# Will this change to a Trainium2 kernel pass its check?

The kernel runs 3 model parts in a row (pe, gru, lumina) on the 8 cores of one Trainium2 chip. It is written with Tile and Bass and kept as a source tree under src/, which a build step joins into one file. The check builds it, runs it in the instruction-level simulator with the race detector on, and compares the outputs with a reference. The source before the change passes.

## The change

~~~diff
--- a/src/common/norm.py
+++ b/src/common/norm.py
@@ -12,13 +12,15 @@
     k.act.after(k.act, m)
     m = k.act.mark(nc.scalar.activation(out=rstd, in_=ln, func=ACT.Exp, scale=-0.5))
     return m
-def feature_norm(k, x, x_mark, parts, c, sq, ln, rstd, chunks, n, width, eps, banks, out, gain, bias, free=None):
+def feature_norm(k, x, x_mark, parts, c, sq, ln, rstd, chunks, n, width, eps, banks, out, gain, bias, idle=None):
     nc, sb = k.nc, k.sb
     total = sums(k, parts, banks[0], n)
     mean = sb.bank(banks[0])[:, 0:n].unsqueeze(1).broadcast_to([P, chunks, n])
     k.dve.after(k.pe, total)
     k.dve.after(k.dve, x_mark)
     centred = k.dve.mark(nc.vector.scalar_tensor_tensor(out=c, in0=mean, scalar=-1.0 / width, in1=x, op0=ALU.mult, op1=ALU.add))
+    if idle:
+        idle(0)
     k.act.after(k.dve, centred)
     half = chunks // 2
     squares = []
@@ -26,13 +28,13 @@
         m = k.act.mark(nc.scalar.activation(out=sq[:, a:b], in_=c[:, a:b], func=ACT.Square))
         squares += [(sq[:, i], k.act, m) for i in range(a, b)]
     total = sums(k, squares, banks[1], n)
+    if idle:
+        idle(1)
     m = root(k, banks[1], n, total, width, eps, ln, rstd)
     k.dve.after(k.act, m)
     k.dve.after(k.dve, centred)
     m = k.dve.mark(nc.vector.tensor_mul(c, c, rstd.unsqueeze(1).broadcast_to([P, chunks, n])))
     k.dve.after(k.dve, m)
-    if free:
-        k.dve.after(*free)
     for i in range(chunks):
         inst = nc.vector.tensor_scalar(out=out[:, i], in0=c[:, i], scalar1=gain(i), scalar2=bias(i), op0=ALU.mult, op1=ALU.add)
     return k.dve.mark(inst)
--- a/src/common/vectors.py
+++ b/src/common/vectors.py
@@ -46,16 +46,13 @@
         at = COL[name][0]
         for i, src in enumerate((a, b)):
             batch.load(engine, k.sb.v_rows[at : at + 1, 64 * i : 64 * i + 64], ins[src][:].rearrange("(r p) -> r p", r=1))
-def turn(k, batch, bank, free):
+def turn(k, batch, bank):
     nc, sb = k.nc, k.sb
     n = N_ALL
     ps = sb.bank_bf(bank)[:, 0:n]
     batch.done(k.pe)
-    k.pe.after(*free)
-    m = k.pe.mark(nc.tensor.transpose(ps, sb.v_rows[0:n, :], sb.k_ident[0:n, 0:n]))
-    k.dve.after(k.pe, m)
-    m = k.dve.mark(nc.vector.tensor_copy(sb.v_cols[:, 0:n], ps))
-    k.dve.after(k.dve, m)
-    nc.vector.tensor_mul(sb.v_bols[:, :], col(k, "pe_b_o", 0, 8), col(k, "pe_ls_a", 0, 8))
-    return k.dve.mark(nc.vector.tensor_mul(sb.v_bdls[:, :], col(k, "pe_b_down", 0, 8), col(k, "pe_ls_m", 0, 8)))
+    k.act.after(k.pe, k.pe.mark(nc.tensor.transpose(ps, sb.v_rows[0:n, :], sb.k_ident[0:n, 0:n])))
+    k.pool.after(k.act, k.act.mark(nc.scalar.copy(sb.v_cols[:, 0:n], ps)))
+    nc.gpsimd.tensor_mul(sb.v_bols[:, :], col(k, "pe_b_o", 0, 8), col(k, "pe_ls_a", 0, 8))
+    return k.pool.chain(nc.gpsimd.tensor_mul(sb.v_bdls[:, :], col(k, "pe_b_down", 0, 8), col(k, "pe_ls_m", 0, 8)))
 
--- a/src/lumina/layer.py
+++ b/src/lumina/layer.py
@@ -4,23 +4,17 @@
     for key, out, in_ in load.projection_weights(k):
         k.stream.push(key, out, in_, [(k.pe, k.up_done[7])])
 def prefetch_late(k):
-    for key, out, in_ in (*load.mod_weights(k), *load.mlp_weights(k)):
+    for key, out, in_ in load.mlp_weights(k):
         k.stream.push(key, out, in_, [(k.pe, k.down_done)])
 class Beside:
     def __init__(self, k):
-        self.k, self.mark = k, None
-        self.silu = mod.condition(k)
-        self.batch, self.angles = enter.load_angles(k), None
-    def part(self, first, count):
-        self.mark = mod.columns(self.k, self.silu, first, count)
-        if first + count == 9:
-            mod.send(self.k, self.mark)
+        self.k, self.batch, self.angles = k, enter.load_angles(k), None
     def turn_angles(self, first):
         self.angles = enter.tables(self.k, self.batch, first)
         self.k.pe.after(self.k.act, self.angles)
     def calls(self, first):
         free = []
-        return [lambda: free.extend(first()), lambda: self.turn_angles(free)] + [lambda i=i: self.part(3 * i, 3) for i in range(3)]
+        return [lambda: free.extend(first()), lambda: self.turn_angles(free)]
 def heads(k, early, angles, x, y1):
     sb = k.sb
     y1.send(k, 0, 64, sb.g_y1[0:64, 0], (k.act, early()))
--- a/src/lumina/load.py
+++ b/src/lumina/load.py
@@ -9,8 +9,9 @@
     loads.append(("l_w_o1", sb.l_w_o[0:64, 1], ins["lumina_w_o"][128:192, :]))
     return loads
 def mod_weights(k):
-    src = rows(k, "lumina_w_mod")
-    return [(f"l_mod{i}", k.sb.l_w_mod[:, :, 384 * i : 384 * i + 384], src[:, :, 384 * i : 384 * i + 384]) for i in range(3)]
+    sb, src = k.sb, rows(k, "lumina_w_mod")
+    parts = ((sb.l_w_mod1, 768, 256), (sb.l_w_mod0, 0, 768), (sb.l_w_mod2, 1024, 128))
+    return [(f"l_mod{i}", dst[:, :, :], src[:, :, at : at + n]) for i, (dst, at, n) in enumerate(parts)]
 def mlp_weights(k):
     sb = k.sb
     return [(n, dst, rows(k, src)) for n, dst, src in (
--- a/src/lumina/mod.py
+++ b/src/lumina/mod.py
@@ -1,25 +1,30 @@
 from src.common import vectors
-from src.common.names import ACT, ALU, P
+from src.common.names import ACT, P
 from src.lumina.config import GAIN_A, GAIN_M, KC
 BANK = 7
 def vector(k, which, c=0, count=1):
     at = KC * which + c
     return k.sb.l_mod[:, :, :].rearrange("p r j -> p (r j)")[:, at : at + count]
-def condition(k):
+def condition(k, cols):
     nc, sb = k.nc, k.sb
     cond = vectors.col(k, "lumina_cond", 0, KC)
-    k.dve.after(k.act, k.act.mark(nc.scalar.activation(out=sb.l_th[:, :], in_=cond, func=ACT.Tanh, scale=0.5)))
-    k.dve.chain(nc.vector.scalar_tensor_tensor(out=sb.l_th[:, :], in0=sb.l_th[:, :], scalar=1.0, in1=cond, op0=ALU.add, op1=ALU.mult))
-    return k.dve.mark(nc.vector.tensor_scalar_mul(sb.l_silu[:, :], sb.l_th[:, :], 0.5))
+    k.act.after(*cols)
+    k.pool.after(*cols)
+    k.pool.after(k.act, k.act.mark(nc.scalar.activation(out=sb.l_th[:, :], in_=cond, func=ACT.Tanh, scale=0.5)))
+    k.pool.chain(nc.gpsimd.tensor_mul(sb.l_c0[:, :], sb.l_th[:, :], cond))
+    k.pool.chain(nc.gpsimd.tensor_add(sb.l_c0[:, :], sb.l_c0[:, :], cond))
+    return k.pool.mark(nc.gpsimd.tensor_scalar_mul(sb.l_silu[:, :], sb.l_c0[:, :], 0.5))
+def chunk(k, j, silu):
+    nc, sb = k.nc, k.sb
+    w, key, at = (sb.l_w_mod0, "l_mod1", j) if j < 6 else (sb.l_w_mod1, "l_mod0", j - 6) if j < 8 else (sb.l_w_mod2, "l_mod2", 0)
+    k.pe.after(k.pool, silu)
+    k.stream.wait(k.pe, key)
+    for c in range(KC):
+        inst = nc.tensor.matmul(sb.bank(BANK)[:, j : j + 1], lhsT=w[:, c, at * P : (at + 1) * P], rhs=sb.l_silu[:, c : c + 1], start=(c == 0), stop=(c == KC - 1))
+    return inst
 def columns(k, silu, first, count):
-    nc, sb = k.nc, k.sb
-    ps = sb.bank(BANK)
-    k.pe.after(k.dve, silu)
     for j in range(first, first + count):
-        if j % 3 == 0:
-            k.stream.wait(k.pe, f"l_mod{j // 3}")
-        for c in range(KC):
-            inst = nc.tensor.matmul(ps[:, j : j + 1], lhsT=sb.l_w_mod[:, c, j * P : (j + 1) * P], rhs=sb.l_silu[:, c : c + 1], start=(c == 0), stop=(c == KC - 1))
+        inst = chunk(k, j, silu)
     return k.pe.mark(inst)
 def send(k, mark):
     nc, sb = k.nc, k.sb
--- a/src/lumina/plan.py
+++ b/src/lumina/plan.py
@@ -6,16 +6,19 @@
 ROWS = (
     ("l_w_qkv", W0, (P, 12, 576), BF, "down", "l_qkv"),
     ("l_w_o", W0 + 13824, (P, 2, 1536), BF, "down", "l_wo"),
-    ("l_w_mod", W0 + 19968, (P, 12, 1152), BF, "gru", "gru"),
+    ("l_w_mod0", A0 + 29184, (P, 12, 768), BF, "wo", "wo"),
+    ("l_w_mod1", 4096, (P, 12, 256), BF, "att", "wo"),
+    ("l_w_mod2", A0 + 20736, (P, 12, 128), BF, "wo", "wo"),
     ("l_w_gate", W0 + 47616, (P, 12, 512), BF, "gru", "l_ff"),
     ("l_w_up", W0 + 59904, (P, 12, 512), BF, "gru", "l_ff"),
     ("l_w_down", W0 + 72192, (P, 4, 1536), BF, "gru", "l_down"),
-    ("l_silu", 3264, (P, 12), BF, "start", "gru"),
+    ("l_silu", 3264, (P, 12), BF, "start", "wo"),
     ("l_modown", 3296, (P, 9), F32, "start", "gru"),
     ("l_mod", 3360, (P, 8, 9), F32, "start", "end"),
     ("l_g1", 3648, (P, 12), F32, "start", "end"),
     ("l_g2", 3712, (P, 12), F32, "start", "end"),
     ("l_th", 3776, (P, 12), F32, "start", "gru"),
+    ("l_c0", 3872, (P, 12), F32, "start", "gru"),
     ("l_n", L0, (P, 768), BF, "l_in", "l_in"),
     ("l_nT", L0 + 1536, (P, 6, 32), BF, "l_in", "l_in"),
     ("l_nall", L0 + 2304, (P, 8, 6, 32), BF, "gru_out", "l_in"),
--- a/src/pe/first.py
+++ b/src/pe/first.py
@@ -43,6 +43,6 @@
         if i is not None:
             marks[i] = project.products(k, p, i, CHUNKS[i], [(k.act, n.copied[t - 1]), (k.dve, scaled)])
             project.raw(k, p, i, CHUNKS[i][3], marks[i])
-    k.norms, p.blank = n, blank(k)
+    k.norms, p.blank, p.last = n, blank(k), marks[2][2]
     return p
 
--- a/src/pe/layer.py
+++ b/src/pe/layer.py
@@ -1,8 +1,11 @@
 from src.common import consts, tables, vectors
 from src.common.lines import Batch
+from src.common.warm import warm
 from src.gru import layer as gru_layer
 from src.lumina import layer as lumina_layer
-from src.pe import attention, first, load, mlp, output
+from src.lumina import load as lumina_load
+from src.lumina import mod
+from src.pe import attention, first, load, mlp, output, project
 from src.pe.config import TILES
 class Loads:
     def __init__(self, k):
@@ -31,10 +34,22 @@
     load.own_rows(k, loads.own)
     for key, out, in_ in load.down_weights(k)[4:]:
         k.stream.push(key, out, in_, [(k.dve, k.norms.rows[TILES - 1])])
+    for key, out, in_ in lumina_load.mod_weights(k)[:1]:
+        k.stream.push(key, out, in_, [(k.pe, projected.last)])
+    k.cols = vectors.turn(k, loads.late, project.BANK_SPARE)
+    silu = mod.condition(k, (k.pool, k.cols))
     s = attention.run(k, projected)
-    cols = vectors.turn(k, loads.late, 0, s.max_ring.read[s.max_ring.count - 2])
     x_mark = output.own_transposed(k, loads.own, (2, 3), (s.max_ring.read[s.max_ring.count - 1],) * 2)
-    h2 = output.run(k, x_mark, s)
+    for key, out, in_ in lumina_load.mod_weights(k)[1:]:
+        k.stream.push(key, out, in_, [(k.dve, x_mark)])
+    def idle(i):
+        if i == 0:
+            k.pe.after(k.dve, s.divided[2, 1])
+            k.mod = mod.columns(k, silu, 0, 9)
+        else:
+            warm(k, 6, 8)
+            mod.send(k, k.mod)
+    h2 = output.run(k, x_mark, s, idle)
     tables.use(k, tables.GELU)
     act, x2_mark = mlp.up(k, h2)
     tables.use(k, tables.GATES)
--- a/src/pe/output.py
+++ b/src/pe/output.py
@@ -16,10 +16,11 @@
         k.dve.after(k.pe, k.pe.mark(inst))
         mark = k.dve.mark(nc.vector.tensor_copy(sb.pe_xT[:, 4 * half : 4 * half + 4], ps))
     return mark
-def run(k, x_mark, attention):
+def run(k, x_mark, attention, idle):
     nc, sb = k.nc, k.sb
     bias = sb.v_bols[:, :].unsqueeze(2).broadcast_to([P, KC, OWN])
     k.dve.after(k.dve, x_mark)
+    k.dve.after(k.pool, k.cols)
     for h in range(2):
         k.dve.after(k.pe, attention.weighed[2, 9, h])
     added = k.dve.mark(nc.vector.tensor_tensor(out=sb.pe_x2[:, :, :], in0=sb.pe_xT[:, :, :], in1=bias, op=ALU.add))
@@ -44,6 +45,6 @@
     k.wo_done = k.pe.n
     return norm.feature_norm(
         k, sb.pe_x2[:, :, :], read[KC - 1], parts, sb.pe_c[:, :, :], sb.pe_sq[:, :, :], sb.pe_rstd[:, 1], sb.pe_rstd[:, 0], KC, OWN, WIDTH,
-        sb.k_eps[:, 0:1], BANKS_NORM, sb.pe_h2[:, :, :], lambda i: vectors.col(k, "pe_g_m", i), lambda i: vectors.col(k, "pe_b_m", i),
+        sb.k_eps[:, 0:1], BANKS_NORM, sb.pe_h2[:, :, :], lambda i: vectors.col(k, "pe_g_m", i), lambda i: vectors.col(k, "pe_b_m", i), idle,
     )
 
~~~

## Review

The diff moves lumina's mod weights into l_w_mod0, l_w_mod1 and l_w_mod2, and runs vectors.turn, mod.condition, mod.columns and mod.send much earlier. Which lines of src/ use the mod calls, the Beside class, v_cols and k.cols?

~~~text
$ grep -rnE 'mod\.(condition|columns|send)|mod_weights|Beside|beside|prefetch_late|v_cols|v_bols|v_bdls|k\.cols|vectors\.turn|turn\(|feature_norm|l_w_mod|BANK_SPARE|def warm|warm\(' src
src/pe/first.py:22:    norm.turn(k, n, 0, (0, 1), project.BANK_SPARE, 10)
src/pe/first.py:30:            norm.turn(k, n, t - 1, (0, 1), project.BANK_SPARE, IDLE.get(t - 1, 0))
src/pe/first.py:40:            project.turn(k, p, i, CHUNKS[i], tables.copied[5], k.dve if i == 2 else k.pool)
src/pe/norm.py:30:def turn(k, s, t, banks, spare, idle):
src/pe/norm.py:33:    warm(k, spare, idle)
src/pe/output.py:21:    bias = sb.v_bols[:, :].unsqueeze(2).broadcast_to([P, KC, OWN])
src/pe/output.py:45:    return norm.feature_norm(
src/pe/layer.py:35:    cols = vectors.turn(k, loads.late, 0, s.max_ring.read[s.max_ring.count - 2])
src/pe/mlp.py:23:    bias = sb.v_bdls[:, :].unsqueeze(2).broadcast_to([P, KC, OWN])
src/pe/project.py:4:BANK_Q, BANK_K, BANKS_TURN, BANK_V, BANK_SPARE = 2, 3, (4, 5), 6, 7
src/pe/project.py:61:def turn(k, s, i, chunk, tables, adder):
src/pe/attention.py:26:def weigh(k, s, j, beside):
src/pe/attention.py:31:    scored, beside = {}, list(beside)
src/pe/attention.py:38:        if beside:
src/pe/attention.py:39:            beside.pop(0)()
src/pe/attention.py:45:    for rest in beside:
src/gru/state.py:14:def turn(k, s, ready):
src/gru/steps.py:72:    g.turned[0], g.heads[0], g.tails[0] = state.turn(k, 0, [])
src/gru/steps.py:89:        g.turned[s + 1], g.heads[s + 1], g.tails[s + 1] = state.turn(k, s + 1, [(k.dve, ready)])
src/schedule.py:13:        lumina.prefetch_late(k)
src/schedule.py:14:        beside = lumina.Beside(k)
src/schedule.py:20:        g, late, early = gru.run(k, entry, beside.calls(rows_of_y0))
src/schedule.py:26:        lumina.heads(k, early, beside.angles, x, y1)
src/common/norm.py:15:def feature_norm(k, x, x_mark, parts, c, sq, ln, rstd, chunks, n, width, eps, banks, out, gain, bias, free=None):
src/common/warm.py:1:def warm(k, bank, count):
src/common/vectors.py:17:    ("v_cols", 2048, (P, P), F32, "start", "end"),
src/common/vectors.py:18:    ("v_bols", 2560, (P, 8), F32, "start", "end"),
src/common/vectors.py:19:    ("v_bdls", 2592, (P, 8), F32, "start", "end"),
src/common/vectors.py:31:    return k.sb.v_cols[:, at + i : at + i + count]
src/common/vectors.py:49:def turn(k, batch, bank, free):
src/common/vectors.py:57:    m = k.dve.mark(nc.vector.tensor_copy(sb.v_cols[:, 0:n], ps))
src/common/vectors.py:59:    nc.vector.tensor_mul(sb.v_bols[:, :], col(k, "pe_b_o", 0, 8), col(k, "pe_ls_a", 0, 8))
src/common/vectors.py:60:    return k.dve.mark(nc.vector.tensor_mul(sb.v_bdls[:, :], col(k, "pe_b_down", 0, 8), col(k, "pe_ls_m", 0, 8)))
src/lumina/output.py:34:    h2 = norm.feature_norm(
src/lumina/layer.py:6:def prefetch_late(k):
src/lumina/layer.py:7:    for key, out, in_ in (*load.mod_weights(k), *load.mlp_weights(k)):
src/lumina/layer.py:9:class Beside:
src/lumina/layer.py:12:        self.silu = mod.condition(k)
src/lumina/layer.py:15:        self.mark = mod.columns(self.k, self.silu, first, count)
src/lumina/layer.py:17:            mod.send(self.k, self.mark)
(48 lines in all)
~~~

The grep listed the callers: feature_norm in src/pe/output.py line 45 and src/lumina/output.py line 34, and the v_bdls reader in src/pe/mlp.py line 23. The diff places l_w_mod0 at A0 plus 29184, l_w_mod1 at byte 4096 and l_w_mod2 at A0 plus 20736, in src/lumina/plan.py. Which tiles and phases does that file show around the rows?

~~~text
$ cat -n src/lumina/plan.py | sed -n '1,60p'
1	from src.common.names import BF, F32, P
2	from src.pe.plan import A0
3	W0 = 68608
4	V0 = 4096
5	L0, L1 = A0, A0 + 29184 + 18048
6	ROWS = (
7	    ("l_w_qkv", W0, (P, 12, 576), BF, "down", "l_qkv"),
8	    ("l_w_o", W0 + 13824, (P, 2, 1536), BF, "down", "l_wo"),
9	    ("l_w_mod", W0 + 19968, (P, 12, 1152), BF, "gru", "gru"),
10	    ("l_w_gate", W0 + 47616, (P, 12, 512), BF, "gru", "l_ff"),
11	    ("l_w_up", W0 + 59904, (P, 12, 512), BF, "gru", "l_ff"),
12	    ("l_w_down", W0 + 72192, (P, 4, 1536), BF, "gru", "l_down"),
13	    ("l_silu", 3264, (P, 12), BF, "start", "gru"),
14	    ("l_modown", 3296, (P, 9), F32, "start", "gru"),
15	    ("l_mod", 3360, (P, 8, 9), F32, "start", "end"),
16	    ("l_g1", 3648, (P, 12), F32, "start", "end"),
17	    ("l_g2", 3712, (P, 12), F32, "start", "end"),
18	    ("l_th", 3776, (P, 12), F32, "start", "gru"),
19	    ("l_n", L0, (P, 768), BF, "l_in", "l_in"),
20	    ("l_nT", L0 + 1536, (P, 6, 32), BF, "l_in", "l_in"),
21	    ("l_nall", L0 + 2304, (P, 8, 6, 32), BF, "gru_out", "l_in"),
22	    ("l_xT", L1, (P, 6, 32), BF, "l_in", "l_wo"),
23	    ("l_angx", W0 + 84480, (P, 8, 2, 32, 2), BF, "gru", "gru"),
24	    ("l_angn", W0 + 86528, (P, 2, 2, 32), BF, "gru", "gru"),
25	    ("l_cosT", W0 + 86784, (P, 256), BF, "gru", "l_qkv"),
26	    ("l_sinT", W0 + 87296, (P, 256), BF, "gru", "l_qkv"),
27	    ("l_recv", V0, (P, 8, 384), BF, "l_in", "l_down"),
28	    ("l_h2all", V0 + 6144, (P, 8, 12, 32), BF, "l_in", "l_ff"),
29	    ("l_hT", V0 + 12288, (P, 12, 256), BF, "l_in", "l_qkv"),
30	    ("l_sq", V0 + 18432, (P, 3, 256), BF, "l_qkv", "l_qkv"),
31	    ("l_rs", V0 + 19968, (P, 3, 256), F32, "l_qkv", "l_qkv"),
32	    ("l_ln", V0 + 23040, (P, 3, 256), F32, "l_qkv", "l_qkv"),
33	    ("l_qg", V0 + 26112, (P, 3, 256), BF, "l_qkv", "l_qkv"),
34	    ("l_t1", V0 + 27648, (P, 3, 256), BF, "l_qkv", "l_qkv"),
35	    ("l_t2", V0 + 29184, (P, 3, 256), BF, "l_qkv", "l_qkv"),
36	    ("l_qa", V0 + 30720, (P, 3, 256), BF, "l_in", "l_att"),
37	    ("l_ka", V0 + 32256, (P, 3, 256), BF, "l_in", "l_att"),
38	    ("l_va", V0 + 33792, (P, 2, 3, 128), BF, "l_in", "l_att"),
39	    ("l_PT", V0 + 35328, (P, 3, 2, 256), BF, "l_att", "l_att"),
40	    ("l_lnr", V0 + 38400, (P, 2, 256), F32, "l_att", "l_att"),
41	    ("l_rl", V0 + 40448, (P, 2, 256), F32, "l_att", "l_att"),
42	    ("l_m2", V0 + 42496, (P, 6), F32, "l_att", "l_att"),
43	    ("l_mix", V0 + 42528, (P, 2, 256), BF, "l_att", "l_wo"),
44	    ("l_send", V0 + 43552, (P, 8, 12, 32), BF, "l_wo", "l_down"),
45	    ("l_x2", V0 + 18432, (P, 12, 32), F32, "l_wo", "l_down"),
46	    ("l_x2b", V0 + 19968, (P, 12, 32), BF, "l_wo", "l_wo"),
47	    ("l_c", V0 + 20736, (P, 12, 32), F32, "l_wo", "l_wo"),
48	    ("l_sq2", V0 + 22272, (P, 12, 32), BF, "l_wo", "l_wo"),
49	    ("l_rstd", V0 + 23040, (P, 2, 32), F32, "l_wo", "l_wo"),
50	    ("l_h2", V0 + 23296, (P, 12, 32), BF, "l_wo", "l_wo"),
51	    ("l_hid", V0 + 24064, (P, 4, 256), BF, "l_ff", "l_down"),
52	    ("l_sg", V0 + 26112, (P, 2, 256), F32, "l_ff", "l_ff"),
53	    ("l_c2", V0 + 28160, (P, 12, 32), F32, "l_down", "l_down"),
54	    ("l_y", V0 + 29696, (P, 12, 32), BF, "l_down", "end"),
55	    ("l_yn", V0 + 30464, (32, 1536), BF, "l_down", "end"),
56	)
57	HEADS_USE = (
58	    "k_mats", "k_eps", "k_minus", "v_cols", "pe_y0", "g_w_o", "g_hC", "g_b_o", "g_y1", "l_mod", "l_g1", "l_g2", "l_nall", "l_hT", "l_cosT", "l_sinT",
59	    "l_sq", "l_rs", "l_ln", "l_qg", "l_t1", "l_t2", "l_qa", "l_ka", "l_va", "l_PT", "l_lnr", "l_rl", "l_m2", "l_mix", "l_send", "l_recv", "l_w_qkv",
60	    "l_w_o",
~~~

The diff's rows in src/lumina/plan.py use the phases "att" and "wo", which belong likely to the pe layer, and the grep listed src/pe/layer.py. Which pe tiles lie where, in bytes and phases, in the pe plan, src/pe/plan.py?

~~~text
$ cat -n src/pe/plan.py | sed -n '1,75p'
1	from src.common.names import BF, F32, P
2	W_QKV, W_O, W_UP, W_DN, A0 = 4096, 10240, 26624, 92160, 157696
3	X_TILES = W_DN + 45056
4	DN_HEAD = 16
5	ROWS = (
6	    ("w_qkv", W_QKV, (P, 3, 8, P), BF, "start", "qkv"),
7	    ("w_o", W_O, (P, 8, 1024), BF, "start", "wo"),
8	    ("w_up", W_UP, (P, 8, 8, 512), BF, "start", "up"),
9	    ("w_dn", W_DN, (P, DN_HEAD, 1024), BF, "start", "down"),
10	    ("w_dn_tail", W_DN + DN_HEAD * 2048, (P, 32 - DN_HEAD, 1024), BF, "att", "down"),
11	    ("pe_x", X_TILES, (P, 10, 1024), BF, "start", "qkv"),
12	    ("pe_hT", A0, (P, 8, 1280), BF, "start", "qkv"),
13	    ("pe_hn", W_DN + 32768, (P, 4, 1024), BF, "start", "qkv"),
14	    ("pe_qb", A0 + 24576, (P, 2, 512), BF, "start", "qkv"),
15	    ("pe_t1", A0 + 26624, (P, 2, 512), BF, "start", "qkv"),
16	    ("pe_t2", W_DN + 40960, (P, 2, 512), BF, "start", "qkv"),
17	    ("pe_cvb", A0 + 28672, (P, P), F32, "start", "qkv"),
18	    ("pe_qa", A0 + 29184, (P, 2, 1280), BF, "start", "att"),
19	    ("pe_ka", A0 + 34304, (P, 2, 1280), BF, "start", "att"),
20	    ("pe_va", A0 + 39424, (P, 10, 256), BF, "start", "att"),
21	    ("pe_cosT", A0 + 44544, (P, 1280), BF, "start", "qkv"),
22	    ("pe_sinT", A0 + 47104, (P, 1280), BF, "start", "qkv"),
23	    ("pe_mixall", A0 + 49664, (P, 8, 160), BF, "start", "wo"),
24	    ("v_bqkv", A0 + 53504, (1, 3, P), BF, "start", "qkv"),
25	    ("pe_angn", A0 + 52224, (P, 2, 10, 32), BF, "start", "qkv"),
26	    ("pe_angx", W_DN + 43008, (P, 8, 2, 32, 2), BF, "start", "qkv"),
27	    ("pe_PT0", A0, (P, 10, 512), BF, "att", "att"),
28	    ("pe_PT1", A0 + 10240, (P, 10, 512), BF, "att", "att"),
29	    ("pe_m2", A0 + 20480, (P, 2, 8, 2), F32, "att", "att"),
30	    ("pe_m1", A0 + 20608, (P, 2, 8), F32, "att", "att"),
31	    ("pe_ln", A0 + 20672, (P, 512), F32, "att", "att"),
32	    ("pe_rl", A0 + 22720, (P, 512), F32, "att", "att"),
33	    ("pe_mix", A0 + 24768, (P, 8, 160), BF, "att", "wo"),
34	    ("pe_xo", A0 + 44544, (P, 2, 1024), BF, "att", "att"),
35	    ("pe_xT", A0 + 52224, (P, 8, 160), BF, "att", "wo"),
36	    ("pe_x2", A0, (P, 8, 160), F32, "wo", "down"),
37	    ("pe_x2b", A0 + 5120, (P, 8, 160), BF, "wo", "wo"),
38	    ("pe_c", A0 + 7680, (P, 8, 160), F32, "wo", "wo"),
39	    ("pe_sq", A0 + 12800, (P, 8, 160), BF, "wo", "wo"),
40	    ("pe_h2", A0 + 15360, (P, 8, 160), BF, "wo", "up"),
41	    ("pe_rstd", A0 + 17920, (P, 2, 160), F32, "wo", "wo"),
42	    ("pe_hid", A0 + 29184, (P, 32, 160), BF, "up", "down"),
43	    ("pe_y0", A0 + 19200, (P, 8, 160), BF, "down", "gru_out"),
44	    ("pe_y0n", A0 + 21760, (P, 2, 1024), BF, "down", "gru"),
45	)
~~~

By the two plans l_w_mod0 covers pe_qa, pe_ka, pe_va and the start of pe_xo, l_w_mod2 covers the end of pe_ln and the start of pe_rl, and l_w_mod1 sits on w_qkv. The diff gates the loads of l_w_mod0 and l_w_mod2 on own_transposed's x_mark. In src/pe/output.py, which engines and banks do own_transposed and run use, and which banks does feature_norm take?

~~~text
$ cat -n src/pe/output.py | sed -n '1,50p'
1	from src.common import norm, vectors
2	from src.common.names import ALU, P
3	from src.pe.config import EPS, KC, OWN, WIDTH
4	BANKS = (0, 1, 2, 3)
5	BANKS_NORM = (4, 5)
6	def own_transposed(k, batch, banks, free):
7	    nc, sb = k.nc, k.sb
8	    batch.done(k.pe)
9	    for half in range(2):
10	        ps = sb.bank_bf(banks[half])[:, 0 : 4 * OWN].rearrange("p (k t) -> p k t", k=4)
11	        k.pe.after(*free[half])
12	        for i in range(4):
13	            c = 4 * half + i
14	            nc.tensor.transpose(ps[:, i, 0:P], sb.pe_xo[:, 0, c * P : (c + 1) * P], sb.k_ident[:, :])
15	            inst = nc.tensor.transpose(ps[:, i, P:OWN], sb.pe_xo[0:32, 1, c * P : (c + 1) * P], sb.k_ident[0:32, 0:32])
16	        k.dve.after(k.pe, k.pe.mark(inst))
17	        mark = k.dve.mark(nc.vector.tensor_copy(sb.pe_xT[:, 4 * half : 4 * half + 4], ps))
18	    return mark
19	def run(k, x_mark, attention):
20	    nc, sb = k.nc, k.sb
21	    bias = sb.v_bols[:, :].unsqueeze(2).broadcast_to([P, KC, OWN])
22	    k.dve.after(k.dve, x_mark)
23	    for h in range(2):
24	        k.dve.after(k.pe, attention.weighed[2, 9, h])
25	    added = k.dve.mark(nc.vector.tensor_tensor(out=sb.pe_x2[:, :, :], in0=sb.pe_xT[:, :, :], in1=bias, op=ALU.add))
26	    for j in range(3):
27	        k.x.arrived(k.pe, f"mix{j}")
28	    for i in range(2):
29	        k.stream.wait(k.pe, f"w_o{i}")
30	    k.pe.after(k.dve, x_mark)
31	    read, parts = {}, []
32	    for m in range(KC):
33	        ps = sb.bank(BANKS[m % 4])[:, 0:OWN]
34	        k.pe.after(k.dve, read.get(m - 4))
35	        for r in range(KC):
36	            inst = nc.tensor.matmul(ps, lhsT=sb.w_o[:, r, m * P : (m + 1) * P], rhs=sb.pe_mixall[:, r], start=(r == 0), stop=(r == KC - 1))
37	        k.dve.after(k.pe, k.pe.mark(inst))
38	        k.dve.after(k.dve, added)
39	        read[m] = k.dve.mark(
40	            nc.vector.scalar_tensor_tensor(out=sb.pe_x2[:, m], in0=ps, scalar=vectors.col(k, "pe_ls_a", m), in1=sb.pe_x2[:, m], op0=ALU.mult, op1=ALU.add)
41	        )
42	        k.act.after(k.dve, read[m])
43	        parts.append((sb.pe_x2b[:, m], k.act, k.act.mark(nc.scalar.copy(sb.pe_x2b[:, m], sb.pe_x2[:, m]))))
44	    k.wo_done = k.pe.n
45	    return norm.feature_norm(
46	        k, sb.pe_x2[:, :, :], read[KC - 1], parts, sb.pe_c[:, :, :], sb.pe_sq[:, :, :], sb.pe_rstd[:, 1], sb.pe_rstd[:, 0], KC, OWN, WIDTH,
47	        sb.k_eps[:, 0:1], BANKS_NORM, sb.pe_h2[:, :, :], lambda i: vectors.col(k, "pe_g_m", i), lambda i: vectors.col(k, "pe_b_m", i),
48	    )
~~~

Among the open hazards here are the bytes under l_w_mod0 and l_w_mod2, and bank 7, which the diff lets turn and the mod columns use. In src/pe/attention.py, which engines read pe_va and pe_rl last, what sets divided, weighed and max_ring, and which banks does attention take?

~~~text
$ cat -n src/pe/attention.py | sed -n '1,80p'
1	from src.common import softmax, tables
2	from src.common.names import AXIS, P
3	from src.pe.config import CHUNKS, SCALE, TILES
4	PIECES = ((0, 640), (640, 640))
5	BANKS_MAX, BANKS_SCORE, BANKS_OUT = (0, 2), (4, 5), (6, 7)
6	class State:
7	    def __init__(self):
8	        self.max_ring, self.score_ring = softmax.Pass(BANKS_MAX), softmax.Pass(BANKS_SCORE)
9	        self.rows, self.max_done, self.weighed, self.divided = {}, {}, {}, {}
10	def max_units(k, s, j):
11	    sb, nc = k.sb, k.nc
12	    _, _, t0, n, _, _ = CHUNKS[j]
13	    tiles = n // P
14	    def unit(h, t, i):
15	        q = sb.pe_qa[:, h, t0 + t * P : t0 + (t + 1) * P]
16	        k0, width = PIECES[i]
17	        softmax.max_unit(k, s.max_ring, q, sb.pe_ka[:, h], k0, width, sb.pe_m2[:, j % 2, h * 4 + t, i : i + 1])
18	    def finish():
19	        k.dve.after(*s.max_ring.read[s.max_ring.count - 1])
20	        for h in range(2):
21	            m = sb.pe_m1[:, j % 2, 4 * h : 4 * h + tiles]
22	            mark = k.dve.mark(nc.vector.reduce_max(out=m, in_=sb.pe_m2[:, j % 2, 4 * h : 4 * h + tiles], axis=AXIS.X))
23	            s.rows[j, h] = softmax.max_rows(k, m, mark, tiles, s.max_ring, sb.pe_qa[64:65, h, t0 : t0 + n])
24	    units = [lambda h=h, t=t, i=i: unit(h, t, i) for h in range(2) for t in range(tiles) for i in range(2)]
25	    return units + [finish]
26	def weigh(k, s, j, beside):
27	    sb, nc = k.sb, k.nc
28	    _, _, t0, n, each, own = CHUNKS[j]
29	    probs = (sb.pe_PT0, sb.pe_PT1)
30	    units = [(t, h) for t in range(TILES) for h in range(2)]
31	    scored, beside = {}, list(beside)
32	    for i in range(len(units) + 2):
33	        if i < len(units):
34	            t, h = units[i]
35	            k.pe.after(k.act, s.rows[j, h])
36	            free = (k.pe, s.weighed.get((j - 1, t, h)))
37	            scored[i] = softmax.score_unit(k, s.score_ring, sb.pe_qa[:, h, t0 : t0 + n], sb.pe_ka[:, h, t * P : (t + 1) * P], n, SCALE, probs[h][:, t, 0:n], free)
38	        if beside:
39	            beside.pop(0)()
40	        if i >= 2:
41	            t, h = units[i - 2]
42	            if t == 0:
43	                k.pe.after(k.dve, s.divided.get((j - 1, h)))
44	            s.weighed[j, t, h] = softmax.value_unit(k, sb.bank(BANKS_OUT[h])[:, 0:n], sb.pe_va[:, t, h * P : h * P + P], probs[h][:, t, 0:n], scored[i - 2], t == 0, t == TILES - 1)
45	    for rest in beside:
46	        rest()
47	    last = TILES - 1
48	    outs = [(BANKS_OUT[h], s.weighed[j, last, h], h == 1) for h in range(2)]
49	    inverse = softmax.inverse_sums(k, outs, n, sb.pe_ln, sb.pe_rl, (k.dve, s.divided.get((j - 1, 1))))
50	    k.dve.after(k.act, inverse)
51	    for h in range(2):
52	        mine = slice(64 * h, 64 * h + 64)
53	        k.dve.after(k.pe, s.weighed[j, last, h])
54	        src = sb.bank(BANKS_OUT[h])[mine, 0:n].rearrange("p (c w) -> p c w", w=each)
55	        rec = sb.pe_rl[mine, 0:n].rearrange("p (c w) -> p c w", w=each)
56	        s.divided[j, h] = k.dve.mark(nc.vector.tensor_mul(sb.pe_mix[mine, :, own : own + each], src, rec))
57	    k.pool.after(k.dve, s.divided[j, 1])
58	    k.x.scatter(f"mix{j}", sb.pe_mixall[:, :, own : own + each], sb.pe_mix[:, :, own : own + each])
59	def run(k, p):
60	    s = State()
61	    last = len(CHUNKS) - 1
62	    for i in range(len(CHUNKS)):
63	        for which in range(2):
64	            k.pe.after(p.turns[i, which].adder, p.turns[i, which].done)
65	    k.pe.after(k.dve, p.values[last])
66	    k.pe.after(k.pool, p.blank)
67	    tables.use(k, tables.ATTENTION)
68	    for unit in max_units(k, s, 0):
69	        unit()
70	    for j in range(len(CHUNKS)):
71	        weigh(k, s, j, max_units(k, s, j + 1) if j + 1 < len(CHUNKS) else ())
72	    return s
~~~

In attention.py, DVE's divided is the last reader of pe_rl and stands before own_transposed's x_mark on DVE, and PE reads pe_va before the transposes; those bytes look guarded. BANKS_OUT holds 6 and 7, so bank 7 is now also mod's, and mod.send's read must end before later users. Which banks, waits and tiles does src/pe/mlp.py take?

~~~text
$ cat -n src/pe/mlp.py | sed -n '1,60p'
1	from src.common import vectors
2	from src.common.names import ACT, ALU, P
3	from src.pe.config import HIDDEN, KC, OWN
4	from src.pe.plan import DN_HEAD
5	HC = HIDDEN // P
6	BANKS = (0, 1, 2, 3, 6, 7, 4, 5)
7	BANKS_ROWS = (4, 7)
8	def up(k, ready):
9	    nc, sb = k.nc, k.sb
10	    act = {}
11	    k.pe.after(k.dve, ready)
12	    for j in range(HC):
13	        ps = sb.bank(BANKS[j % 8])[:, 0:OWN]
14	        if j % 4 == 0:
15	            k.stream.wait(k.pe, f"w_up{j // 4}")
16	        k.pe.after(k.act, act.get(j - 8))
17	        for c in range(KC):
18	            inst = nc.tensor.matmul(ps, lhsT=sb.w_up[:, j // 4, c, (j % 4) * P : (j % 4 + 1) * P], rhs=sb.pe_h2[:, c], start=(c == 0), stop=(c == KC - 1))
19	        k.act.after(k.pe, k.pe.mark(inst))
20	        act[j] = k.act.mark(nc.scalar.activation(out=sb.pe_hid[:, j], in_=ps, func=ACT.Gelu_apprx_tanh, bias=vectors.col(k, "pe_b_up", j), scale=1.0))
21	        if j % 4 == 3:
22	            k.up_done[j // 4] = k.pe.n
23	    bias = sb.v_bdls[:, :].unsqueeze(2).broadcast_to([P, KC, OWN])
24	    k.dve.after(k.dve, ready)
25	    return act, k.dve.mark(nc.vector.tensor_tensor(out=sb.pe_x2[:, :, :], in0=sb.pe_x2[:, :, :], in1=bias, op=ALU.add))
26	def down(k, act, x2_mark, follow):
27	    nc, sb = k.nc, k.sb
28	    y = {}
29	    for m in range(KC):
30	        ps = sb.bank(BANKS[m % 4])[:, 0:OWN]
31	        k.pe.after(k.act, act[24 + m % 4])
32	        k.pe.after(k.dve, y.get(m - 4))
33	        for j in range(HC):
34	            if m == 0:
35	                k.pe.after(k.act, act[j])
36	                if j % 4 == 0:
37	                    k.stream.wait(k.pe, f"w_dn{j // 4}")
38	            w = sb.w_dn[:, j] if j < DN_HEAD else sb.w_dn_tail[:, j - DN_HEAD]
39	            inst = nc.tensor.matmul(ps, lhsT=w[:, m * P : (m + 1) * P], rhs=sb.pe_hid[:, j], start=(j == 0), stop=(j == HC - 1))
40	        k.dve.after(k.pe, k.pe.mark(inst))
41	        k.dve.after(k.dve, x2_mark)
42	        y[m] = k.dve.mark(
43	            nc.vector.scalar_tensor_tensor(out=sb.pe_y0[:, m], in0=ps, scalar=vectors.col(k, "pe_ls_m", m), in1=sb.pe_x2[:, m], op0=ALU.mult, op1=ALU.add)
44	        )
45	        follow(m, y[m])
46	    k.down_done = k.pe.n
47	    return y
48	def rows(k, y):
49	    nc, sb = k.nc, k.sb
50	    a, b = sb.bank_bf(BANKS_ROWS[0]), sb.bank_bf(BANKS_ROWS[1])[0:32]
51	    for m in range(KC):
52	        k.pe.after(k.dve, y[m])
53	        nc.tensor.transpose(a[:, m * P : (m + 1) * P], sb.pe_y0[:, m, 0:P], sb.k_ident[:, :])
54	        inst = nc.tensor.transpose(b[:, m * P : (m + 1) * P], sb.pe_y0[:, m, P:OWN], sb.k_ident[:, :])
55	    turned = k.pe.mark(inst)
56	    k.act.after(k.pe, turned)
57	    k.dve.after(k.pe, turned)
58	    wide = k.act.mark(nc.scalar.copy(sb.pe_y0n[:, 0], a))
59	    return wide, k.dve.mark(nc.vector.tensor_copy(sb.pe_y0n[0:32, 1], b))
~~~

The diff shows send in src/lumina/mod.py, whose new chunk reads l_silu and writes columns 0 to 8 of bank 7. On which engine does send copy bank 7 out, into which tile, through which collective or semaphore, and who collects l_mod afterwards?

~~~text
$ cat -n src/lumina/mod.py | sed -n '1,55p'
1	from src.common import vectors
2	from src.common.names import ACT, ALU, P
3	from src.lumina.config import GAIN_A, GAIN_M, KC
4	BANK = 7
5	def vector(k, which, c=0, count=1):
6	    at = KC * which + c
7	    return k.sb.l_mod[:, :, :].rearrange("p r j -> p (r j)")[:, at : at + count]
8	def condition(k):
9	    nc, sb = k.nc, k.sb
10	    cond = vectors.col(k, "lumina_cond", 0, KC)
11	    k.dve.after(k.act, k.act.mark(nc.scalar.activation(out=sb.l_th[:, :], in_=cond, func=ACT.Tanh, scale=0.5)))
12	    k.dve.chain(nc.vector.scalar_tensor_tensor(out=sb.l_th[:, :], in0=sb.l_th[:, :], scalar=1.0, in1=cond, op0=ALU.add, op1=ALU.mult))
13	    return k.dve.mark(nc.vector.tensor_scalar_mul(sb.l_silu[:, :], sb.l_th[:, :], 0.5))
14	def columns(k, silu, first, count):
15	    nc, sb = k.nc, k.sb
16	    ps = sb.bank(BANK)
17	    k.pe.after(k.dve, silu)
18	    for j in range(first, first + count):
19	        if j % 3 == 0:
20	            k.stream.wait(k.pe, f"l_mod{j // 3}")
21	        for c in range(KC):
22	            inst = nc.tensor.matmul(ps[:, j : j + 1], lhsT=sb.l_w_mod[:, c, j * P : (j + 1) * P], rhs=sb.l_silu[:, c : c + 1], start=(c == 0), stop=(c == KC - 1))
23	    return k.pe.mark(inst)
24	def send(k, mark):
25	    nc, sb = k.nc, k.sb
26	    k.dve.after(k.pe, mark)
27	    k.pool.after(k.dve, k.dve.mark(nc.vector.tensor_add(sb.l_modown[:, :], sb.bank(BANK)[:, 0:9], vectors.col(k, "lumina_b_mod", 0, 9))))
28	    k.x.gather("mod", sb.l_mod[:, :, :], sb.l_modown[:, :])
29	def gains(k):
30	    nc, sb = k.nc, k.sb
31	    k.x.arrived(k.dve, "mod")
32	    nc.vector.tensor_scalar_add(sb.l_g1[:, :], vector(k, GAIN_A, 0, KC), 1.0)
33	    return k.dve.mark(nc.vector.tensor_scalar_add(sb.l_g2[:, :], vector(k, GAIN_M, 0, KC), 1.0))
~~~

DVE's read of bank 7 in send precedes the rstd product and the final DVE mark that mlp.up waits for, so bank 7 closes on those lines. Open: the order of the stream queue, the mod gather's semaphores, chain's return value, the ACT table holding Tanh, the GRU's early tiles under the new bytes. Where are those defined in src/?

~~~text
$ grep -rnE 'class (Stream|Batch|Eng|X|Exch|Queue)|def (push|wait|gather|scatter|arrived|chain|use|max_rows|issue)\b|^(ATTENTION|GELU|GATES|NORM)|ATTENTION *=|PHASES|Tanh|\("(g|s|k|c)_[A-Za-z0-9_]*", [^(]*\([^)]*\), [A-Z0-9]+, "(start|att|wo|qkv|up)"' src
src/gru/steps.py:5:GATES = {"r": slice(0, 1), "z": slice(1, 2), "r n": slice(0, 3, 2), "z n": slice(1, 3)}
src/gru/steps.py:56:    tanh = k.act.mark(nc.scalar.activation(out=sb.g_n[:, :], in_=sb.g_t[:, :], func=ACT.Tanh))
src/common/lines.py:11:    def chain(self, inst):
src/common/lines.py:19:class Batch:
src/common/stream.py:2:class Stream:
src/common/stream.py:8:    def push(self, key, out, in_, free=()):
src/common/stream.py:17:    def wait(self, line, key):
src/common/tables.py:1:ATTENTION = "natural_log_exp_and_others"
src/common/tables.py:2:GELU = "gelu_apprx_tanh_and_others"
src/common/tables.py:3:GATES = "sigmoid_and_others"
src/common/tables.py:5:def use(k, name):
src/common/results.py:11:    def arrived(self, k, line):
src/common/consts.py:5:    ("k_mats", 0, (P, 4, P), BF, "start", "end"),
src/common/consts.py:6:    ("k_minus", 1024, (P, P), F32, "start", "end"),
src/common/consts.py:7:    ("k_neghalf", 3200, (P, 1), F32, "start", "end"),
src/common/consts.py:8:    ("k_eps", 3232, (P, 4), F32, "start", "end"),
src/common/exchange.py:1:class Exchange:
src/common/exchange.py:14:    def gather(self, key, dst, src, behind=None):
src/common/exchange.py:16:    def scatter(self, key, dst, src, behind=None):
src/common/exchange.py:18:    def arrived(self, line, key):
src/common/softmax.py:21:def max_rows(k, m, mark, count, ring, q_row):
src/lumina/mod.py:11:    k.dve.after(k.act, k.act.mark(nc.scalar.activation(out=sb.l_th[:, :], in_=cond, func=ACT.Tanh, scale=0.5)))
~~~

The grep pointed to src/common/exchange.py and src/common/stream.py. A further hazard: the mod gather now leaves in the wo phase, so it no longer proves peers past down, while l_nall at A0 plus 2304 overlaps pe_x2. Does src/lumina/enter.py, which Beside calls for angles, write l_nall remotely, and behind which waits?

~~~text
$ cat -n src/lumina/enter.py | sed -n '1,60p'
1	from src.common import consts, rope
2	from src.common.lines import Batch
3	from src.common.names import ALU, P
4	from src.lumina import load, mod
5	from src.lumina.config import EPS, KC, SHIFT_A, XC
6	BANK_X, BANK_N, BANKS_ANGLES = 5, 6, (4, 7)
7	def turn(k, rows, mark, bank, out, copier):
8	    ps = k.sb.bank_bf(bank)[:, 0 : XC * 32]
9	    k.pe.after(*mark)
10	    for c in range(XC):
11	        inst = k.nc.tensor.transpose(ps[:, c * 32 : (c + 1) * 32], rows[:, c * P : (c + 1) * P], k.sb.k_ident[0:32, 0:32])
12	    copier.after(k.pe, k.pe.mark(inst))
13	    copy = k.nc.scalar.copy if copier is k.act else k.nc.vector.tensor_copy
14	    return copier.mark(copy(out.rearrange("p c t -> p (c t)"), ps))
15	def norm_and_send(k, g, rows_mark):
16	    nc, sb = k.nc, k.sb
17	    y = sb.g_y1[0:32, 1]
18	    k.dve.after(k.act, rows_mark)
19	    for i in range(2):
20	        inst = nc.vector.bn_stats(sb.v_st[0:32, 0, i], y[:, 384 * i : 384 * i + 384])
21	    k.dve.chain(inst)
22	    stats = k.dve.mark(nc.vector.bn_aggr(sb.v_mv[0:32, 0], sb.v_st[0:32, 0].rearrange("p a b -> p (a b)")))
23	    rs = sb.v_rs[0:32, 0:1]
24	    k.pool.after(k.dve, stats)
25	    k.pool.chain(nc.gpsimd.tensor_scalar_add(rs, sb.v_mv[0:32, 0, 1:2], EPS))
26	    root = k.pool.mark(consts.inverse_root(k, rs, 1, 32))
27	    k.dve.after(k.pool, root)
28	    k.dve.after(k.dve, stats)
29	    n = k.dve.mark(nc.vector.tensor_scalar(out=sb.l_n[0:32, :], in0=y, scalar1=sb.v_mv[0:32, 0, 0:1], scalar2=rs, op0=ALU.subtract, op1=ALU.mult))
30	    k.pe.after(k.act, g.heads[6])
31	    k.pe.after(k.dve, g.tails[6])
32	    x = turn(k, y, (k.act, rows_mark), BANK_X, sb.l_xT[:, :, :], k.act)
33	    k.pool.after(k.dve, turn(k, sb.l_n[0:32, :], (k.dve, n), BANK_N, sb.l_nT[:, :, :], k.dve))
34	    k.x.gather("nall", sb.l_nall[:, :, :, :].rearrange("p r c t -> p r (c t)"), sb.l_nT[:, :, :].rearrange("p c t -> p (c t)"), (k.pool, "mod"))
35	    return x
36	def load_angles(k):
37	    batch = Batch(k.tc, "l_angles")
38	    k.pool.after(k.pe, k.down_done)
39	    load.angles(k, batch)
40	    return batch
41	def tables(k, batch, free):
42	    sb = k.sb
43	    for line, mark in free:
44	        k.pe.after(line, mark)
45	    batch.done(k.pool)
46	    tables = rope.Tables(sb.l_angx, BANKS_ANGLES)
47	    for i, out in enumerate((sb.l_cosT, sb.l_sinT)):
48	        tables.add(k, sb.l_angn[:, i], out[:, :].rearrange("p (c s b) -> p s c b", s=2, b=16))
49	    return tables.copied[1]
50	def blank(k):
51	    nc, sb = k.nc, k.sb
52	    nc.vector.memset(sb.l_qa[64:128, :, :], 0.0)
53	    nc.vector.memset(sb.l_ka[64:128, :, :], 1.0)
54	    return k.dve.mark(nc.vector.memset(sb.l_va[:, :, :, :], 1.0))
55	def spread(k, gains):
56	    nc, sb = k.nc, k.sb
57	    k.x.arrived(k.dve, "nall")
58	    k.dve.after(k.dve, gains)
59	    marks = []
60	    for c in range(KC):
~~~

Whether peers are proved ready is decided by the gather and arrived calls that the earlier grep placed at lines 14 and 18 of src/common/exchange.py. Which semaphores, keys, queue engine and 'behind' waits does the Exchange class use?

~~~text
$ cat -n src/common/exchange.py | sed -n '1,50p'
1	class Exchange:
2	    def __init__(self, tc, nc):
3	        self.tc, self.nc = tc, nc
4	        self.left, self.sent = tc.alloc_semaphore("exchange_left"), 0
5	        self.came = {}
6	    def send(self, key, dst, src, behind=None, **pattern):
7	        if behind:
8	            self.arrived(*behind)
9	        sem = self.tc.alloc_semaphore(f"came_{key}")
10	        self.nc.gpsimd.remote_dma_broadcast_einops(dst, src, sem, self.left, **pattern)
11	        self.sent += self.nc.gpsimd.remote_dma_broadcast_local_sem_inc
12	        self.came[key] = (sem, 16)
13	        return self.sent
14	    def gather(self, key, dst, src, behind=None):
15	        return self.send(key, dst, src, behind, repeat="R p f -> S p R f")
16	    def scatter(self, key, dst, src, behind=None):
17	        return self.send(key, dst, src, behind, rearrange="R p S f -> S p R f")
18	    def arrived(self, line, key):
19	        sem, value = self.came[key]
20	        if line.seen.get(key, 0) < value:
21	            line.e.wait_ge(sem, value)
22	            line.seen[key] = value
23	    def departed(self, line, sent):
24	        if line.seen.get("left", 0) < sent:
25	            line.e.wait_ge(self.left, sent)
26	            line.seen["left"] = sent
~~~

Yes: enter.py line 34 gathers l_nall into the peers behind mod's arrival, as exchange.py lines 6 to 22 implement; mod now leaves before mlp.up and mlp.down read pe_x2 over those bytes. Does any other exchange, arrival or barrier between down and nall prove that every peer has finished down?

~~~text
$ grep -rnE '\.x\.(gather|scatter|send|arrived|departed)|remote_dma|barrier|collective|all_reduce|core_sync|norm_and_send|wait_ge|\.send\(|alloc_semaphore' src
src/pe/output.py:27:        k.x.arrived(k.pe, f"mix{j}")
src/pe/layer.py:42:        k.x.departed(line, k.x.sent)
src/pe/attention.py:58:    k.x.scatter(f"mix{j}", sb.pe_mixall[:, :, own : own + each], sb.pe_mix[:, :, own : own + each])
src/schedule.py:17:            y0.send(k, 0, 128, sb.pe_y0n[:, 0], (k.act, wide))
src/schedule.py:18:            y0.send(k, 128, 32, sb.pe_y0n[0:32, 1], (k.dve, narrow))
src/schedule.py:21:        x = enter.norm_and_send(k, g, late)
src/schedule.py:22:        y1.send(k, 64, 32, sb.g_y1[0:32, 1], (k.act, late))
src/schedule.py:31:        y2.send(k, 0, 32, sb.l_yn[:, :], (k.act, rows))
src/schedule.py:32:        k.x.departed(k.pool, k.x.sent)
src/common/sections.py:6:    fin = k.tc.alloc_semaphore(f"fin_{name}")
src/common/lines.py:4:        self.sem = tc.alloc_semaphore(f"line_{name}")
src/common/lines.py:17:            self.e.wait_ge(line.sem, value)
src/common/lines.py:21:        self.name, self.sem, self.n = name, tc.alloc_semaphore(f"batch_{name}"), 0
src/common/lines.py:28:            line.e.wait_ge(self.sem, self.n)
src/common/stream.py:5:        self.sems = [tc.alloc_semaphore(f"stream_{i}") for i in range(LANES)]
src/common/stream.py:11:            self.sp.e.wait_ge(self.sems[lane], 16 * (i // LANES))
src/common/stream.py:22:            line.e.wait_ge(self.sems[lane], value)
src/common/results.py:9:        k.x.send(key, self.buf[:, at : at + n, :], src, repeat="R p f -> S R p f")
src/common/results.py:13:            k.x.arrived(line, key)
src/common/exchange.py:4:        self.left, self.sent = tc.alloc_semaphore("exchange_left"), 0
src/common/exchange.py:9:        sem = self.tc.alloc_semaphore(f"came_{key}")
src/common/exchange.py:10:        self.nc.gpsimd.remote_dma_broadcast_einops(dst, src, sem, self.left, **pattern)
src/common/exchange.py:11:        self.sent += self.nc.gpsimd.remote_dma_broadcast_local_sem_inc
src/common/exchange.py:15:        return self.send(key, dst, src, behind, repeat="R p f -> S p R f")
src/common/exchange.py:17:        return self.send(key, dst, src, behind, rearrange="R p S f -> S p R f")
src/common/exchange.py:21:            line.e.wait_ge(sem, value)
src/common/exchange.py:25:            line.e.wait_ge(self.left, sent)
src/lumina/reduce.py:6:    k.x.departed(line, free)
src/lumina/reduce.py:11:    k.x.scatter(key, k.sb.l_recv[:, :, :], k.sb.l_send[:, :, :, :].rearrange("p s m t -> p s (m t)"), (k.pool, behind))
src/lumina/reduce.py:14:    k.x.arrived(k.pe, key)
src/lumina/output.py:39:    k.x.gather("h2", sb.l_h2all[:, :, :, :].rearrange("p r c t -> p r (c t)"), sb.l_h2[:, :, :].rearrange("p c t -> p (c t)"), (k.pool, "att"))
src/lumina/layer.py:17:            mod.send(self.k, self.mark)
src/lumina/layer.py:26:    y1.send(k, 0, 64, sb.g_y1[0:64, 0], (k.act, early()))
src/lumina/mlp.py:8:    k.x.arrived(k.pe, "h2")
src/lumina/mod.py:28:    k.x.gather("mod", sb.l_mod[:, :, :], sb.l_modown[:, :])
src/lumina/mod.py:31:    k.x.arrived(k.dve, "mod")
src/lumina/enter.py:15:def norm_and_send(k, g, rows_mark):
src/lumina/enter.py:34:    k.x.gather("nall", sb.l_nall[:, :, :, :].rearrange("p r c t -> p r (c t)"), sb.l_nT[:, :, :].rearrange("p c t -> p (c t)"), (k.pool, "mod"))
src/lumina/enter.py:57:    k.x.arrived(k.dve, "nall")
~~~

The grep listed the exchanges and the arrivals called on k.x in src/: between mlp.down and nall it shows y0.send at src/schedule.py lines 17 and 18, and results.py line 13 awaits arrivals for a result. Does schedule.py order any arrival of y0, or any other proof that peers ended down, before norm_and_send at line 21?

~~~text
$ cat -n src/schedule.py | sed -n '1,45p'
1	from src.common.results import Rows
2	from src.common.sections import passage, trunk
3	from src.gru import layer as gru
4	from src.lumina import enter, plan
5	from src.lumina import layer as lumina
6	from src.pe import layer as pe
7	from src.pe import mlp
8	def run(k):
9	    sb = k.sb
10	    y0, y1, y2 = Rows(k, "y0", 160, 1024), Rows(k, "y1", 96, 768), Rows(k, "y2", 32, 1536)
11	    with trunk(k, "trunk"):
12	        y, entry = pe.run(k)
13	        lumina.prefetch_late(k)
14	        beside = lumina.Beside(k)
15	        def rows_of_y0():
16	            wide, narrow = mlp.rows(k, y)
17	            y0.send(k, 0, 128, sb.pe_y0n[:, 0], (k.act, wide))
18	            y0.send(k, 128, 32, sb.pe_y0n[0:32, 1], (k.dve, narrow))
19	            return (k.act, wide), (k.dve, narrow)
20	        g, late, early = gru.run(k, entry, beside.calls(rows_of_y0))
21	        x = enter.norm_and_send(k, g, late)
22	        y1.send(k, 64, 32, sb.g_y1[0:32, 1], (k.act, late))
23	        y0.arrived(k, k.sp)
24	    y0.store(k, k.outs[0], 10, 0)
25	    with passage(k, "heads", plan.HEADS_USE, (y1.buf,)):
26	        lumina.heads(k, early, beside.angles, x, y1)
27	        y1.arrived(k, k.sp)
28	    y1.store(k, k.outs[1], 6, 0)
29	    with passage(k, "tail", plan.TAIL_USE, (y2.buf,)):
30	        rows = lumina.tail(k, x)
31	        y2.send(k, 0, 32, sb.l_yn[:, :], (k.act, rows))
32	        k.x.departed(k.pool, k.x.sent)
33	        y2.arrived(k, k.sp)
34	    y2.store(k, k.outs[2], 2, 0)
~~~

No: schedule.py awaits y0 at line 23 on k.sp, after norm_and_send at line 21, so no arrival from y0 stands before nall. The hazard on l_nall against pe_x2 stays unguarded by the lines read. Stream lane order, Tanh's table, chain's return value, l_w_mod1's gate and the GRU plan were not read and stay open. What does the check report?

## Verdict

1. The change moves mod.send from Beside, built after pe.run (schedule.py 12-14), into feature_norm of pe/output.py, before mlp.up and mlp.down.
2. Bank 7: DVE reads it in mod.send before the final norm mark, which PE awaits at mlp.py 11. Closed.
3. l_w_mod0 and l_w_mod2: the loads await x_mark on DVE. PE reads pe_va before the transposes, and DVE reads pe_rl in divided before that mark. Closed for those readers.
4. Heaviest: enter.py 34 writes l_nall on peers behind arrival of "mod". By the plans, l_nall is A0+2304 to A0+5376 (8*6*32*2 = 3072 bytes); pe_x2 is A0 to A0+5120 (8*160*4), live until down. Before, mod's arrival from every core came after its mlp.down program, with DVE's add into l_modown behind DVE's pe_x2 reads. Now pool sends mod behind a DVE add that stands before the pe_x2 accesses at mlp.py 25 and 43.
5. The grep of exchanges shows no other arrival between them: mix precedes mod, and y0.arrived follows nall (schedule.py 23). A peer's nall write is therefore unordered with a slower core's pe_x2 accesses: a data race, even where timing leaves values right.
6. Still open: stream lanes, l_w_mod1's gate, Tanh's table, chain's return and early GRU tiles. These are weighed below step 4.

Forecast: data race.

## The check

~~~text
tile_stack_pe_gru_lumina.py: 44 modules, 1663 lines
E   concourse.bass_interp.WorkerRaceCondition: Worker process crashed during simulation: 1 (exit code 1), 2 (exit code 1), 4 (exit code 1), 5 (exit code 1), 8 (exit code 1)
E   Worker 1 raised bass_rust.RaceCondition: Multi-core race on timed_kernel/l_nall_189: prior op issued by core 0, current op issued by core 7 (detected on core 0)
E   WRITE(timed_kernel/l_nall_189) without proper synchronization with prior op READ(timed_kernel/pe_x2_146) which is core 0 DVE instruction #158, but this WRITE is only synchronized with core 0 DVE instructions through #131.
E   Prior Instruction I-2544 : DVE TensorScalarPtr wait:S[line_pe]>=255 out=[dt.bfloat16@timed_kernel/pe_y0_153_set+1120:[[1280, 128], [1, 160]]] in=[dt.float32@psum_banks_set+1536:[[4096, 128], [1, 160]], dt.float32@timed_kernel/v_cols_106_set+47:[[128, 128], [1, 1]], dt.float32@timed_kernel/pe_x2_146_set+1120:[[1280, 128], [1, 160]]] op0=AluOpType.mult reverse0=False op1=AluOpType.add reverse1=False apply_transpose=False is_tensor_scalar_addr=False is_scalar_tensor_tensor=True is_tensor_tensor_scan=False negate_second_output=False  update:S[line_dve]++1 layer=timed_kernel
E   Current Instruction I-3500 :  PL RemoteDMABroadcastHostgenTriggerAnt wait:S[came_mod]>=16 out=[dt.bfloat16@timed_kernel/l_nall_189_set:[[1536, 128], [1, 1536]]] in=[dt.bfloat16@timed_kernel/l_nT_188_set:[[192, 128], [1, 192]]] contiguous_bytes=384 remote_sem=137 remote_sem_name=came_nall local_sem_update=SyncUpdate(sync_type='semaphore', id=112, ant_name='exchange_left', update_mode='sem-add-imm', update_value=16, update_reg=None) src_stride_d=0 src_stride_i=262144 src_stride_j=0 dst_stride_s=384 dst_stride_i=262144 dst_stride_j=0 dim_i=128 dim_j=1 dst_shared=False cce=0 cce_dtype=0 replica_group_size=8 port_peer_only=False  layer=timed_kernel
E   Prior READ AP: PhysicalAccessPattern(ap=[[1280, 128], [1, 160]], offset=1120, dtype=dt.float32, dynamic_ap_info=None, memref='timed_kernel/pe_x2_146', memsetref='timed_kernel/pe_x2_146_set', shape_register=None, bass_ap=None)
E   Current WRITE AP: PhysicalAccessPattern(ap=[[1536, 128], [1, 192]], offset=1344, dtype=dt.bfloat16, dynamic_ap_info=None, memref='timed_kernel/l_nall_189', memsetref='timed_kernel/l_nall_189_set', shape_register=None, bass_ap=None)
E   Shadow view of prior READ:874
E   Shadow view of current WRITE:2002
E   Prior Instruction Traceback:
E     File "test_sim_stack_pe_gru_lumina.py", line 1161, in test_tile_stack_pe_gru_lumina
E       _rtest()
E     File "test_sim_stack_pe_gru_lumina.py", line 867, in test_tile_stack_pe_gru_lumina
E       _ret = tile_stack_pe_gru_lumina_kernel(tc, ins, outs)
E     File "src/main.py:35, in tile_stack_pe_gru_lumina_kernel
E       schedule__run(k)
E     File "src/schedule.py:12, in schedule__run
E       y, entry = pe_layer__run(k)
E     File "src/pe/layer.py:61, in pe_layer__run
E       return pe_mlp__down(k, act, x2_mark, entry.chunk), entry
E     File "src/pe/mlp.py:43, in pe_mlp__down
E       nc.vector.scalar_tensor_tensor(out=sb.pe_y0[:, m], in0=ps, scalar=common_vectors__col(k, "pe_ls_m", m), in1=sb.pe_x2[:, m], op0=common_names__ALU.mult, op1=common_names__ALU.add)
E   Current Instruction Traceback:
E     File "test_sim_stack_pe_gru_lumina.py", line 1161, in test_tile_stack_pe_gru_lumina
E       _rtest()
E     File "test_sim_stack_pe_gru_lumina.py", line 867, in test_tile_stack_pe_gru_lumina
E       _ret = tile_stack_pe_gru_lumina_kernel(tc, ins, outs)
E     File "src/main.py:35, in tile_stack_pe_gru_lumina_kernel
E       schedule__run(k)
E     File "src/schedule.py:21, in schedule__run
E       x = lumina_enter__norm_and_send(k, g, late)
E     File "src/lumina/enter.py:34, in lumina_enter__norm_and_send
E       k.x.gather("nall", sb.l_nall[:, :, :, :].rearrange("p r c t -> p r (c t)"), sb.l_nT[:, :, :].rearrange("p c t -> p (c t)"), (k.pool, "mod"))
E     File "src/common/exchange.py:15, in gather
E       return self.send(key, dst, src, behind, repeat="R p f -> S p R f")
E     File "src/common/exchange.py:10, in send
E       self.nc.gpsimd.remote_dma_broadcast_einops(dst, src, sem, self.left, **pattern)
E     File "concourse/bass.py", line 830, in remote_dma_broadcast_einops
E   (The other workers' errors are in this exception's `raised`, and on stderr.)
1 failed
~~~

## Finding the cause

The check names the nall gather of core 7 at enter.py 34 against core 0's DVE read of pe_x2 at src/pe/mlp.py 43, as wait came_mod at least 16 no longer covers it. y0's send follows down and goes out through src/common/results.py. Which key, engine, destination and marks does it use?

~~~text
$ cat -n src/common/results.py | sed -n '1,40p'
1	from src.common.names import BF, CORES
2	class Rows:
3	    def __init__(self, k, name, rows, width):
4	        self.name, self.pieces = name, []
5	        self.buf = k.nc.dram_tensor(f"rows_{name}", [CORES, rows, width], BF)
6	    def send(self, k, at, n, src, ready):
7	        key = f"{self.name}_{at}"
8	        k.pool.after(*ready)
9	        k.x.send(key, self.buf[:, at : at + n, :], src, repeat="R p f -> S R p f")
10	        self.pieces.append(key)
11	    def arrived(self, k, line):
12	        for key in self.pieces:
13	            k.x.arrived(line, key)
14	        line.e.clobber_nop([line.e.lower_ap(self.buf[:, :, :])])
15	    def store(self, k, out, blocks, first):
16	        n = CORES * 16
17	        dst = out[first * n : (first + blocks) * n, :].rearrange("(i c b) d -> c i (b d)", c=CORES, b=16)
18	        src = self.buf[:, 16 * first : 16 * (first + blocks), :].rearrange("c (i b) d -> c i (b d)", b=16)
19	        k.nc.sync.dma_start(out=dst, in_=src)
~~~

A new order for nall must also cover the other tiles that share l_nall's bytes at A0 plus 2304 on the peers. Which plan rows in src/ place tiles from A0, including those of the GRU, and in which phases?

~~~text
$ grep -rnE '^ +\("[a-z_A-Z0-9]+", .*"gru|^(from src.pe.plan|[A-Z0-9_, ]+ = .*A0)|"gru_out"' src
src/pe/mlp.py:4:from src.pe.plan import DN_HEAD
src/pe/plan.py:43:    ("pe_y0", A0 + 19200, (P, 8, 160), BF, "down", "gru_out"),
src/pe/plan.py:44:    ("pe_y0n", A0 + 21760, (P, 2, 1024), BF, "down", "gru"),
src/pe/load.py:3:from src.pe.plan import DN_HEAD
src/gru/plan.py:2:from src.pe.plan import A0
src/gru/plan.py:4:G0 = A0 + 29184 + 10240
src/gru/plan.py:6:    ("g_w_in", W0, (P, 6, 2304), BF, "down", "gru"),
src/gru/plan.py:7:    ("g_w_back", W0 + 27648, (P, 6, 2304), BF, "down", "gru"),
src/gru/plan.py:8:    ("g_w_o", W0 + 55296, (P, 6, 768), BF, "down", "gru_out"),
src/gru/plan.py:9:    ("g_h", G0, (P, 2, 192), F32, "down", "gru"),
src/gru/plan.py:10:    ("g_hb", G0 + 1536, (P, 192), BF, "down", "gru"),
src/gru/plan.py:11:    ("g_hT", G0 + 1920, (P, 6, 7, 32), BF, "down", "gru_out"),
src/gru/plan.py:12:    ("g_xT", G0 + 4608, (P, 6, 6, 32), BF, "down", "gru_out"),
src/gru/plan.py:13:    ("g_b_in", G0 + 6912, (1, 2304), BF, "down", "gru"),
src/gru/plan.py:14:    ("g_b_o", G0 + 11520, (1, 768), BF, "down", "gru_out"),
src/gru/plan.py:15:    ("g_r", A0 + 25856, (P, 192), F32, "gru", "gru"),
src/gru/plan.py:16:    ("g_z", A0 + 26624, (P, 192), F32, "gru", "gru"),
src/gru/plan.py:17:    ("g_xn", A0 + 34688, (P, 2, 192), F32, "gru", "gru"),
src/gru/plan.py:18:    ("g_u", A0 + 28160, (P, 192), F32, "gru", "gru"),
src/gru/plan.py:19:    ("g_t", A0 + 28928, (P, 192), F32, "gru", "gru"),
src/gru/plan.py:20:    ("g_n", A0 + 29696, (P, 192), F32, "gru", "gru"),
src/gru/plan.py:21:    ("g_hC", A0 + 33536, (P, 6, 6, 16), BF, "gru", "gru_out"),
src/gru/plan.py:22:    ("g_y1", A0 + 30464, (P, 2, 768), BF, "gru", "l_in"),
src/common/arena.py:4:STAGES = ("start", "qkv", "att", "wo", "up", "down", "gru", "gru_out", "l_in", "l_qkv", "l_att", "l_wo", "l_ff", "l_down", "end")
src/lumina/plan.py:2:from src.pe.plan import A0
src/lumina/plan.py:5:L0, L1 = A0, A0 + 29184 + 18048
src/lumina/plan.py:12:    ("l_w_gate", W0 + 47616, (P, 12, 512), BF, "gru", "l_ff"),
src/lumina/plan.py:13:    ("l_w_up", W0 + 59904, (P, 12, 512), BF, "gru", "l_ff"),
src/lumina/plan.py:14:    ("l_w_down", W0 + 72192, (P, 4, 1536), BF, "gru", "l_down"),
src/lumina/plan.py:16:    ("l_modown", 3296, (P, 9), F32, "start", "gru"),
src/lumina/plan.py:20:    ("l_th", 3776, (P, 12), F32, "start", "gru"),
src/lumina/plan.py:21:    ("l_c0", 3872, (P, 12), F32, "start", "gru"),
src/lumina/plan.py:24:    ("l_nall", L0 + 2304, (P, 8, 6, 32), BF, "gru_out", "l_in"),
src/lumina/plan.py:26:    ("l_angx", W0 + 84480, (P, 8, 2, 32, 2), BF, "gru", "gru"),
src/lumina/plan.py:27:    ("l_angn", W0 + 86528, (P, 2, 2, 32), BF, "gru", "gru"),
src/lumina/plan.py:28:    ("l_cosT", W0 + 86784, (P, 256), BF, "gru", "l_qkv"),
src/lumina/plan.py:29:    ("l_sinT", W0 + 87296, (P, 256), BF, "gru", "l_qkv"),
~~~

The order of the GRU's beside calls decides when y0 leaves relative to the GRU's own tiles. Where does src/ take those calls, and where does it read l_mod beyond gains?

~~~text
$ grep -rnE 'beside|l_mod\b|gains\(|vector\(k|x_mark|k\.cols|came|"mod"|"y0"' src
src/pe/output.py:19:def run(k, x_mark, attention, idle):
src/pe/output.py:22:    k.dve.after(k.dve, x_mark)
src/pe/output.py:23:    k.dve.after(k.pool, k.cols)
src/pe/output.py:31:    k.pe.after(k.dve, x_mark)
src/pe/layer.py:39:    k.cols = vectors.turn(k, loads.late, project.BANK_SPARE)
src/pe/layer.py:40:    silu = mod.condition(k, (k.pool, k.cols))
src/pe/layer.py:42:    x_mark = output.own_transposed(k, loads.own, (2, 3), (s.max_ring.read[s.max_ring.count - 1],) * 2)
src/pe/layer.py:44:        k.stream.push(key, out, in_, [(k.dve, x_mark)])
src/pe/layer.py:52:    h2 = output.run(k, x_mark, s, idle)
src/pe/attention.py:26:def weigh(k, s, j, beside):
src/pe/attention.py:31:    scored, beside = {}, list(beside)
src/pe/attention.py:38:        if beside:
src/pe/attention.py:39:            beside.pop(0)()
src/pe/attention.py:45:    for rest in beside:
src/schedule.py:10:    y0, y1, y2 = Rows(k, "y0", 160, 1024), Rows(k, "y1", 96, 768), Rows(k, "y2", 32, 1536)
src/schedule.py:14:        beside = lumina.Beside(k)
src/schedule.py:20:        g, late, early = gru.run(k, entry, beside.calls(rows_of_y0))
src/schedule.py:26:        lumina.heads(k, early, beside.angles, x, y1)
src/common/norm.py:15:def feature_norm(k, x, x_mark, parts, c, sq, ln, rstd, chunks, n, width, eps, banks, out, gain, bias, idle=None):
src/common/norm.py:20:    k.dve.after(k.dve, x_mark)
src/common/exchange.py:5:        self.came = {}
src/common/exchange.py:9:        sem = self.tc.alloc_semaphore(f"came_{key}")
src/common/exchange.py:12:        self.came[key] = (sem, 16)
src/common/exchange.py:19:        sem, value = self.came[key]
src/lumina/output.py:22:def finish(k, x_mark):
src/lumina/output.py:25:    gate = mod.vector(k, GATE_A, 0, KC).unsqueeze(2).broadcast_to([P, KC, OWN])
src/lumina/output.py:30:    k.dve.after(k.act, x_mark)
src/lumina/output.py:36:        KC, OWN, WIDTH, sb.k_eps[:, 1:2], BANKS_NORM, sb.l_h2[:, :, :], lambda i: sb.l_g2[:, i : i + 1], lambda i: mod.vector(k, SHIFT_M, i),
src/lumina/layer.py:22:    h = enter.spread(k, mod.gains(k))
src/lumina/mlp.py:41:    gate = mod.vector(k, GATE_M, 0, KC).unsqueeze(2).broadcast_to([P, KC, OWN])
src/lumina/plan.py:17:    ("l_mod", 3360, (P, 8, 9), F32, "start", "end"),
src/lumina/plan.py:61:    "k_mats", "k_eps", "k_minus", "v_cols", "pe_y0", "g_w_o", "g_hC", "g_b_o", "g_y1", "l_mod", "l_g1", "l_g2", "l_nall", "l_hT", "l_cosT", "l_sinT",
src/lumina/plan.py:66:    "k_mats", "k_eps", "l_mod", "l_g2", "l_recv", "l_x2", "l_xT", "l_x2b", "l_c", "l_sq2", "l_rstd", "l_h2", "l_h2all", "l_w_gate", "l_w_up",
src/lumina/mod.py:5:def vector(k, which, c=0, count=1):
src/lumina/mod.py:7:    return k.sb.l_mod[:, :, :].rearrange("p r j -> p (r j)")[:, at : at + count]
src/lumina/mod.py:33:    k.x.gather("mod", sb.l_mod[:, :, :], sb.l_modown[:, :])
src/lumina/mod.py:34:def gains(k):
src/lumina/mod.py:36:    k.x.arrived(k.dve, "mod")
src/lumina/mod.py:37:    nc.vector.tensor_scalar_add(sb.l_g1[:, :], vector(k, GAIN_A, 0, KC), 1.0)
src/lumina/mod.py:38:    return k.dve.mark(nc.vector.tensor_scalar_add(sb.l_g2[:, :], vector(k, GAIN_M, 0, KC), 1.0))
(43 lines in all)
~~~

results.py line 7 names y0's keys y0_0 and y0_128; line 8 puts pool behind the given marks; the plan rows printed show no GRU tile in l_nall's bytes. The other workers' errors were not shown. Does check.log name a race other than l_nall against pe_x2?

~~~text
$ grep -rnE 'raised|RaceCondition|WRITE\(|READ\(|Worker [0-9]' check.log
16:Worker 1 failed:
31:bass_rust.RaceCondition: Multi-core race on timed_kernel/l_nall_189: prior op issued by core 0, current op issued by core 7 (detected on core 0)
78:Worker 8 failed:
93:bass_rust.RaceCondition: Multi-core race on timed_kernel/l_nall_189: prior op issued by core 7, current op issued by core 0 (detected on core 7)
140:Worker 4 failed:
155:bass_rust.RaceCondition: Multi-core race on timed_kernel/l_nall_189: prior op issued by core 3, current op issued by core 7 (detected on core 3)
202:Worker 2 failed:
217:bass_rust.RaceCondition: Multi-core race on timed_kernel/l_nall_189: prior op issued by core 1, current op issued by core 7 (detected on core 1)
264:Worker 5 failed:
279:bass_rust.RaceCondition: Multi-core race on timed_kernel/l_nall_189: prior op issued by core 4, current op issued by core 7 (detected on core 4)
339:E   concourse.bass_interp.WorkerRaceCondition: Worker process crashed during simulation: 1 (exit code 1), 2 (exit code 1), 4 (exit code 1), 5 (exit code 1), 8 (exit code 1)
340:E   Worker 1 raised bass_rust.RaceCondition: Multi-core race on timed_kernel/l_nall_189: prior op issued by core 0, current op issued by core 7 (detected on core 0)
341:E   WRITE(timed_kernel/l_nall_189) without proper synchronization with prior op READ(timed_kernel/pe_x2_146) which is core 0 DVE instruction #158, but this WRITE is only synchronized with core 0 DVE instructions through #131.
384:E   (The other workers' errors are in this exception's `raised`, and on stderr.)
~~~

enter.py 34 needs y0's key in k.x.came before nall is gathered, and schedule.py sends y0 only within the beside calls. Does the GRU run those calls, in src/gru/layer.py as named by schedule.py's import, before the step that yields late?

~~~text
$ cat -n src/gru/layer.py | sed -n '1,50p'
1	from src.common import tables
2	from src.common.lines import Batch
3	from src.gru import load, output, state, steps
4	from src.gru.config import KC
5	def prefetch(k):
6	    up = k.up_done
7	    for items, mark in ((load.input_weights(k), up[0]), (load.recurrent_weights(k), up[3]), (load.output_weights(k), up[5])):
8	        for key, out, in_ in items:
9	            k.stream.push(key, out, in_, [(k.pe, mark)])
10	def small_loads(k, free):
11	    batch = Batch(k.tc, "gru_small")
12	    for line, mark in free:
13	        k.pool.after(line, mark)
14	    load.small(k, batch)
15	    return batch
16	class Entry:
17	    def __init__(self, k, small):
18	        self.k, self.g, self.small, self.spread = k, steps.Steps(), small, None
19	    def chunk(self, c, mark):
20	        if c == 0:
21	            steps.first_state(self.k, self.g, self.small)
22	        if c < KC:
23	            self.spread = state.spread_input(self.k, c, mark)
24	        self.last = mark
25	def run(k, entry, between=()):
26	    sb, g = k.sb, entry.g
27	    steps.run(k, g, entry.spread, entry.last, between)
28	    tables.use(k, tables.ATTENTION)
29	    late = output.rows(k, g, 4, 2, 0, [(k.dve, g.mul_n[5])], sb.g_y1[:, 1])
30	    return g, late, lambda: output.rows(k, g, 0, 4, 2, [(k.act, g.sig_z[5])], sb.g_y1[:, 0])
~~~

The gru steps file was named by the grep for turn at lines 72 and 89 in src/gru/steps.py. At which step does it run the beside calls, so that y0's send precedes the nall gather in pool's order?

~~~text
$ cat -n src/gru/steps.py | sed -n '60,105p'
60	    k.dve.chain(nc.vector.tensor_mul(sb.g_u[:, :], sb.g_u[:, :], sb.g_z[:, :]))
61	    k.dve.after(k.pe, g.turned[s])
62	    return k.dve.mark(nc.vector.tensor_add(sb.g_hb[:, :], sb.g_n[:, :], sb.g_u[:, :]))
63	def keep_state(k, g, s):
64	    sb = k.sb
65	    g.new[s] = k.dve.mark(k.nc.vector.tensor_add(sb.g_h[:, (s + 1) % 2], sb.g_n[:, :], sb.g_u[:, :]))
66	    k.act.after(k.dve, g.new[s])
67	    k.dve.after(k.dve, g.new[s])
68	def first_state(k, g, small):
69	    small.done(k.dve)
70	    small.done(k.pe)
71	    first = k.dve.mark(k.nc.vector.tensor_copy(k.sb.g_h[:, 0], k.sb.g_hb[:, :]))
72	    g.turned[0], g.heads[0], g.tails[0] = state.turn(k, 0, [])
73	    k.dve.after(k.dve, first)
74	def run(k, g, spread, y_last, between):
75	    for i in range(2):
76	        k.stream.wait(k.pe, f"g_w_in{i}")
77	    k.pe.after(k.dve, spread)
78	    k.pe.after(k.dve, y_last)
79	    input_r(k, g, 0)
80	    keep_xn(k, g, 0, input_zn(k, g, 0))
81	    for i in range(8):
82	        k.stream.wait(k.pe, f"g_w_back{i}")
83	    for s in range(STEPS):
84	        ready = gates(k, g, s, state_part(k, g, s))
85	        if s + 1 < STEPS:
86	            mark = input_zn(k, g, s + 1)
87	        if s < len(between):
88	            between[s]()
89	        g.turned[s + 1], g.heads[s + 1], g.tails[s + 1] = state.turn(k, s + 1, [(k.dve, ready)])
90	        keep_state(k, g, s)
91	        if s + 1 < STEPS:
92	            input_r(k, g, s + 1)
93	            keep_xn(k, g, s + 1, mark)
94	        g.compact[s] = state.compact(k, g, s)
95	    return g
~~~

The five race headers in check.log all name l_nall. The GRU's steps.py lines 87 and 88 call rows_of_y0 in step 0, so pool sends y0 before nall. Its marks follow the last y of down through PE's transposes. What does the check return when nall waits for a y0 key?

The message names core 7's nall gather (enter.py 34) writing l_nall on core 0 while core 0's DVE reads pe_x2 at src/pe/mlp.py 43; the wait came_mod at 16 reaches DVE instruction 131, not 158. By the plans, l_nall (A0+2304 to A0+5376) overlaps pe_x2 (A0 to A0+5120). Before the change, Beside sent mod after mlp.down, so its arrival proved that peers had finished with pe_x2. The diff's line mod.send in idle, src/pe/layer.py, sends it inside feature_norm, ahead of mlp.up and mlp.down. Key y0_128 carries the lost proof: pool sends it after the DVE copy in mlp.rows, which follows PE transposes that await each y[m].

~~~diff
--- a/src/lumina/enter.py
+++ b/src/lumina/enter.py
@@ -31,7 +31,7 @@
     k.pe.after(k.dve, g.tails[6])
     x = turn(k, y, (k.act, rows_mark), BANK_X, sb.l_xT[:, :, :], k.act)
     k.pool.after(k.dve, turn(k, sb.l_n[0:32, :], (k.dve, n), BANK_N, sb.l_nT[:, :, :], k.dve))
-    k.x.gather("nall", sb.l_nall[:, :, :, :].rearrange("p r c t -> p r (c t)"), sb.l_nT[:, :, :].rearrange("p c t -> p (c t)"), (k.pool, "mod"))
+    k.x.gather("nall", sb.l_nall[:, :, :, :].rearrange("p r c t -> p r (c t)"), sb.l_nT[:, :, :].rearrange("p c t -> p (c t)"), (k.pool, "y0_128"))
     return x
 def load_angles(k):
     batch = Batch(k.tc, "l_angles")
~~~

The race between l_nall and pe_x2 should be gone, because each nall write will follow the arrival of y0_128 from every core. The check will likely pass; a later race or fault in the stream lanes, which were not read, remains possible.

~~~text
tile_stack_pe_gru_lumina.py: 44 modules, 1663 lines
Relative error of output 0 in the simulator: 2.944e-03
Relative error of output 1 in the simulator: 3.911e-03
Relative error of output 2 in the simulator: 4.379e-03
1 passed
~~~

## Why

In src/lumina/enter.py line 34, pool gathers l_nall into the peers after waiting for came_mod. By the plans, l_nall (from A0+2304) overlaps pe_x2 (A0 to A0+5120, live until "down"). The change sends mod inside feature_norm, before mlp.up and mlp.down, so its arrival no longer shows that a peer has finished with pe_x2. The first run bears this out: core 7's write to l_nall raced with core 0's DVE read #158 of pe_x2 at src/pe/mlp.py line 43, synchronized only through #131. With y0_128 awaited instead, sent after mlp.rows has waited for every y[m], the check passed; nothing else was edited.

In these runs the write to l_nall held where the awaited arrival came from a send ordered after the peer's last read of pe_x2, and raced where that send came before it.

Read before the verdict: src/lumina/plan.py:1-60, src/pe/plan.py:1-75, src/pe/output.py:1-50, src/pe/attention.py:1-80, src/pe/mlp.py:1-60, src/lumina/mod.py:1-55, src/lumina/enter.py:1-60, src/common/exchange.py:1-50, src/schedule.py:1-45.
